# Will this change to a Trainium2 kernel pass its check?

The kernel runs 3 model parts in a row (gpt2xl, stablelm, starcoder3) on the 8 cores of one Trainium2 chip. It is written with Tile and Bass and kept as a source tree under src/, which a build step joins into one file. The check builds it, runs it in the instruction-level simulator with the race detector on, and compares the outputs with a reference. The source before the change passes.

## The change

~~~diff
--- a/src/schedule.py
+++ b/src/schedule.py
@@ -84,9 +84,10 @@
     exchanges.send_y0(m, x)
 def ahead(m, x):
     low, high = m.bank[0:4], m.bank[4:8]
-    block(m, x, 5, high, lambda s: project3.load(m, s))
+    block(m, x, 5, high)
     with section(m, "ahead") as s:
         ready = ahead2.hidden(m, s, m.bank[0:3])
+        project3.load(m, s, ready[0])
         first = ahead2.down(m, s, 0, (m.bank[3], m.bank[4]), ready)
         second = ahead2.down(m, s, 1, (m.bank[5], m.bank[6]), ready)
         first(s)
@@ -95,9 +96,9 @@
         second(s)
     enter3.gather_parts(m, x, 1)
     block(m, x, 2, low, lambda s: (enter3.selectors(m, s), down2.select(m, s, m.hid2, slice(64, 192))))
-    m.todo.add(hidden2.units(m, m.bank[5:8]))
+    block(m, x, 3, high)
+    m.todo.add(hidden2.units(m, m.bank[5:8]) + down2.units(m, (m.bank[7], m.bank[5], m.bank[6])))
 def starcoder3_enter(m, x):
-    low, high = m.bank[0:4], m.bank[4:8]
     with section(m, "rows3") as s:
         mark = enter3.sums(m, s, m.bank[4])
         m.todo.fill(s)
@@ -110,23 +111,35 @@
         m.todo.flush(s)
     project3.scatter(m, x)
     down2.scatter_a(m, x)
-    block(m, x, 3, high)
-    block(m, x, 4, low)
+    block(m, x, 4, m.bank[0:4])
+    with section(m, "finish_b") as s:
+        keys3.load(m, s, m.V3, "v_past")
+        weights(m, s, [(m.wo3, "starcoder3_w_o")])
+        m.todo.fill(s, 5)
+        finish.run(m, s, (2, 3, 4, 5), m.bank[0:4], c1.CHUNKS)
+        m.todo.fill(s, 3)
+        m.todo.flush(s)
+    exchanges.gather_rest(m, x)
+    with section(m, "own3") as s:
+        m.todo.fill(s, 3)
+        enter3.own_columns(m, s)
+        m.stream.load(s, m.bo3w, [(m.bo3w, m.ins["starcoder3_b_o"][None, :].partition_broadcast(24))])
+    down2.scatter_b(m, x, 0)
+    with section(m, "down2") as s:
+        m.todo.fill(s)
+        m.todo.flush(s)
+    down2.scatter_b(m, x, 1)
 def starcoder3_attend(m, x):
     past, new = m.bank[1:3], m.bank[3]
     with section(m, "scores3") as s:
-        turned = rotary3.key(m, s)
-        q = rotary3.query(m, s, m.bank[0])
-        keys3.load(m, s, m.V3, "v_past", q)
-        weights(m, s, [(m.wo3, "starcoder3_w_o")])
-        m.todo.fill(s)
-        views, marks = scores3.past_scores(m, s, q, past)
-        m.todo.fill(s)
-        new_mark = scores3.new_scores(m, s, rotary3.key_columns(m, s, m.bank[4], turned), new)
-        m.todo.fill(s)
-        m.todo.flush(s)
         m.act.tick(m.nc.scalar.activation(m.warm, m.minus_half, mybir.ActivationFunctionType.Exp))
         s.last(m.act, m.warm, m.minus_half)
+        turned = rotary3.key(m, s)
+        views, marks = scores3.past_scores(m, s, rotary3.query(m, s, m.bank[0]), past)
+        new_mark = scores3.new_scores(m, s, rotary3.key_columns(m, s, m.bank[4], turned), new)
+        m.sp.wait(new_mark)
+    exchanges.store_y0(m)
+    exchanges.store_rest(m)
     with section(m, "values3") as s:
         mark = scores3.minus_max(m, s, views, marks, new_mark, new, past, m.bank[0])
         warm.keep(m, s, m.bank[5], 3)
@@ -134,31 +147,16 @@
         warm.keep(m, s, m.bank[5], 2)
         values3.run(m, s, marks, m.bank[4], m.bank[0])
     values3.gather(m, x)
-    with section(m, "finish_b") as s:
-        m.todo.fill(s, 2)
-        finish.run(m, s, (2, 3, 4, 5), m.bank[0:4], c1.CHUNKS)
-        m.todo.fill(s, 3)
-    exchanges.gather_rest(m, x)
-    exchanges.store_y0(m)
 def starcoder3_leave(m, x):
-    m.todo.add(down2.units(m, (m.bank[5], m.bank[6], m.bank[7])))
-    for n in range(2):
-        with section(m, f"down2_{n}") as s:
-            if not n:
-                enter3.own_columns(m, s)
-                m.stream.load(s, m.bo3w, [(m.bo3w, m.ins["starcoder3_b_o"][None, :].partition_broadcast(24))])
-            m.todo.fill(s, 2)
-            m.todo.flush(s)
-        down2.scatter_b(m, x, n)
+    with section(m, "finish2") as s:
+        down2.finish(m, s, m.bank[0])
+        warm.keep(m, s, m.bank[5], 8)
+    down2.send(m, x)
     with section(m, "output3") as s:
         output3.run(m, s, m.bank[4])
     output3.gather(m, x)
-    with section(m, "finish2") as s:
-        down2.finish(m, s, m.bank[0])
-    down2.send(m, x)
-    exchanges.store_rest(m)
+    down2.store(m)
     output3.store(m)
-    down2.store(m)
 def phase(m, sems, outs, *stages):
     with exchange.opened(m, outs, sems) as cc:
         x = exchange.Phase(m, cc)
--- a/src/starcoder3/project.py
+++ b/src/starcoder3/project.py
@@ -1,8 +1,8 @@
 from src.common import gemm
 from src.starcoder3 import config as c
-def load(m, s):
+def load(m, s, *after):
     short = [m.ins["starcoder3_" + n].rearrange("(g p j) n -> p g (j n)", g=6, j=4) for n in ("w_k", "w_v")]
-    ready = m.stream.load(s, m.w3s, [(m.w3s[:, i].rearrange("p (g j) n -> p g (j n)", j=4), w) for i, w in enumerate(short)])
+    ready = m.stream.load(s, m.w3s, [(m.w3s[:, i].rearrange("p (g j) n -> p g (j n)", j=4), w) for i, w in enumerate(short)], *after)
     w_q = m.ins["starcoder3_w_q"].rearrange("(g p j) n -> p g j n", g=6, j=4)
     m.stream.load(s, m.w3, [(m.w3[:, 4 * g:4 * g + 4, 0:384], w_q[:, g]) for g in range(6)])
     copied = key_value_weights(m, s, ready)
~~~

## Review

The change moves section finish_b, the down2 units and their scatters before starcoder3_attend, and moves load calls, among them project3.load (w3s, w3 and b3w) and the loads of V3, wo3 and bo3w. The hunks start near line 84 of src/schedule.py. Which sections, banks and tiles do the unchanged functions around the hunks use?

~~~text
$ cat -n src/schedule.py | sed -n '60,139p'
60	        weights(m, s, [(m.wd2, "stablelm_w_down")], mark)
61	        hidden2.up_weights(m, s)
62	        down2.load_selectors(m, s)
63	    with section(m, "up1") as s:
64	        up.run(m, s, 1, m.bank[0:4], ((0, 1, 2, 3), (4, 5, 6)), loads_of_the_next)
65	def block(m, x, b, banks, before=None):
66	    with section(m, f"down{b}") as s:
67	        if before:
68	            before(s)
69	        down.run(m, s, b, banks)
70	    exchanges.scatter_part(m, x, b)
71	def gpt2xl_down(m, x):
72	    low, high = m.bank[0:4], m.bank[4:8]
73	    block(m, x, 0, high)
74	    block(m, x, 1, low)
75	    with section(m, "up0") as s:
76	        up.run(m, s, 0, high, [(f,) for f in range(4)])
77	        mark = finish.run(m, s, (0, 1), low, c2.STATS, enter2.statistics(m, s))
78	        centred = enter2.centre(m, s, mark)
79	        down2.residual(m, s, centred[0])
80	        down2.select(m, s, m.hidA, slice(0, 64))
81	        up.run(m, s, 0, high, [(f,) for f in range(4, 7)])
82	        enter2.turn(m, s, centred, low[0])
83	    enter2.gather(m, x)
84	    exchanges.send_y0(m, x)
85	def ahead(m, x):
86	    low, high = m.bank[0:4], m.bank[4:8]
87	    block(m, x, 5, high, lambda s: project3.load(m, s))
88	    with section(m, "ahead") as s:
89	        ready = ahead2.hidden(m, s, m.bank[0:3])
90	        first = ahead2.down(m, s, 0, (m.bank[3], m.bank[4]), ready)
91	        second = ahead2.down(m, s, 1, (m.bank[5], m.bank[6]), ready)
92	        first(s)
93	    enter3.gather_parts(m, x, 0)
94	    with section(m, "ahead_b") as s:
95	        second(s)
96	    enter3.gather_parts(m, x, 1)
97	    block(m, x, 2, low, lambda s: (enter3.selectors(m, s), down2.select(m, s, m.hid2, slice(64, 192))))
98	    m.todo.add(hidden2.units(m, m.bank[5:8]))
99	def starcoder3_enter(m, x):
100	    low, high = m.bank[0:4], m.bank[4:8]
101	    with section(m, "rows3") as s:
102	        mark = enter3.sums(m, s, m.bank[4])
103	        m.todo.fill(s)
104	        mark = enter3.spread(m, s, mark, m.bank[0])
105	        m.todo.fill(s)
106	        mark = enter3.centre(m, s, mark, m.bank[0])
107	        h3 = enter3.turn(m, s, mark, m.bank[1])
108	        m.todo.fill(s)
109	        project3.run(m, s, h3, m.bank[2])
110	        m.todo.flush(s)
111	    project3.scatter(m, x)
112	    down2.scatter_a(m, x)
113	    block(m, x, 3, high)
114	    block(m, x, 4, low)
115	def starcoder3_attend(m, x):
116	    past, new = m.bank[1:3], m.bank[3]
117	    with section(m, "scores3") as s:
118	        turned = rotary3.key(m, s)
119	        q = rotary3.query(m, s, m.bank[0])
120	        keys3.load(m, s, m.V3, "v_past", q)
121	        weights(m, s, [(m.wo3, "starcoder3_w_o")])
122	        m.todo.fill(s)
123	        views, marks = scores3.past_scores(m, s, q, past)
124	        m.todo.fill(s)
125	        new_mark = scores3.new_scores(m, s, rotary3.key_columns(m, s, m.bank[4], turned), new)
126	        m.todo.fill(s)
127	        m.todo.flush(s)
128	        m.act.tick(m.nc.scalar.activation(m.warm, m.minus_half, mybir.ActivationFunctionType.Exp))
129	        s.last(m.act, m.warm, m.minus_half)
130	    with section(m, "values3") as s:
131	        mark = scores3.minus_max(m, s, views, marks, new_mark, new, past, m.bank[0])
132	        warm.keep(m, s, m.bank[5], 3)
133	        marks = scores3.exponentials(m, s, views, mark, new, past)
134	        warm.keep(m, s, m.bank[5], 2)
135	        values3.run(m, s, marks, m.bank[4], m.bank[0])
136	    values3.gather(m, x)
137	    with section(m, "finish_b") as s:
138	        m.todo.fill(s, 2)
139	        finish.run(m, s, (2, 3, 4, 5), m.bank[0:4], c1.CHUNKS)
~~~

Lines 85 to 135 show that V3 and wo3 loaded in scores3 after q, and w3s before down block 5; the diff shows V3 and wo3 loading in finish_b and w3s after ready[0]. At which addresses do V3, wo3, w3, w3s, bo3w and the finish tiles lie?

~~~text
$ grep -rnE 'V3|wo3|\bw3s?\b|bo3w|hid2|wd2|base|offset|\bat\(|overlay|arena' src
src/main.py:4:from src.common.arena import Arena
src/main.py:20:    m = SimpleNamespace(tc=tc, nc=nc, outs=[o[:, :] for o in outs], arena=Arena(nc), pid=None)
src/main.py:22:    m.bank = m.arena.bank
src/starcoder3/output.py:10:    pairs = [(one, m.x3own), (one, m.bo3w)] + [(m.mixc[:, h, :], m.wo3[:, h, :]) for h in range(24)]
src/starcoder3/values.py:17:            nc.tensor.matmul(out[:, cols], m.V3[:, a, j, :], m.P3[:, j, cols], start=j == 0, stop=False)
src/starcoder3/values.py:23:    s.last(m.pe, m.V3, m.vnb, mix.f32)
src/starcoder3/project.py:5:    ready = m.stream.load(s, m.w3s, [(m.w3s[:, i].rearrange("p (g j) n -> p g (j n)", j=4), w) for i, w in enumerate(short)])
src/starcoder3/project.py:7:    m.stream.load(s, m.w3, [(m.w3[:, 4 * g:4 * g + 4, 0:384], w_q[:, g]) for g in range(6)])
src/starcoder3/project.py:15:        mark = m.pool.tick(m.nc.gpsimd.tensor_copy(m.w3[:, :, 384 + 32 * i:416 + 32 * i], m.w3s[:, i]))
src/starcoder3/project.py:16:    s.last(m.pool, m.w3, m.w3s)
src/starcoder3/project.py:19:    pairs = [(m.ident[0:24, 0:24], m.b3w)] + [(m.h3T[:, k, :], m.w3[:, k, :]) for k in range(c.KT)]
src/starcoder3/constants.py:13:    nc.gpsimd.affine_select(m.mask3, m.mask3, [[0, 2], [-1, 3], [0, 12]], ALU.is_equal, NEVER, base=0, channel_multiplier=1)
src/starcoder3/constants.py:19:        nc.gpsimd.affine_select(half, half, [[-8, 8], [-1, 8]], ALU.is_equal, 0.0, base=0, channel_multiplier=1)
src/starcoder3/plan.py:1:from src.common.arena import BF16, F32
src/starcoder3/plan.py:4:    p = m.arena.place
src/starcoder3/plan.py:7:    m.V3 = p("V3", "B", 3584, [128, c.PAIRS, c.NJ, 128])
src/starcoder3/plan.py:8:    m.w3 = p("w3", "B", 0, [128, c.KT, 448])
src/starcoder3/plan.py:9:    m.w3s = p("w3s", "E", 13312, [128, 2, c.KT, 32])
src/starcoder3/plan.py:13:    m.wo3 = p("wo3", "B", 21504, [128, c.KT, 384])
src/starcoder3/plan.py:21:    m.arena.whole[m.x3w.tensor.name] = m.x3w
src/starcoder3/plan.py:54:    m.bo3w = p("bo3w", "C", 5632, [24, 384])
src/schedule.py:60:        weights(m, s, [(m.wd2, "stablelm_w_down")], mark)
src/schedule.py:97:    block(m, x, 2, low, lambda s: (enter3.selectors(m, s), down2.select(m, s, m.hid2, slice(64, 192))))
src/schedule.py:120:        keys3.load(m, s, m.V3, "v_past", q)
src/schedule.py:121:        weights(m, s, [(m.wo3, "starcoder3_w_o")])
src/schedule.py:149:                m.stream.load(s, m.bo3w, [(m.bo3w, m.ins["starcoder3_b_o"][None, :].partition_broadcast(24))])
src/common/arena.py:24:        self.base = (nc.sbuf_base + 31) // 32 * 32
src/common/arena.py:34:        t = self.nc.alloc_sbuf_tensor_at(name, list(shape), dtype, offset=self.base + start)[:]
src/common/lines.py:26:            self.ends.setdefault(name, [self.m.arena.whole[name], {}])[1][line.name] = (line, line.n)
src/common/tables.py:1:from src.common.arena import BF16, F32
src/common/tables.py:4:    p = m.arena.place
src/common/consts.py:7:    g.affine_select(m.ident, m.ident, [[-1, 128]], ALU.is_equal, 0.0, base=0, channel_multiplier=1)
src/common/consts.py:9:    g.affine_select(m.mask_qk, m.mask_qk, [[-1, 128]], ALU.is_ge, NEVER, base=0, channel_multiplier=1)
src/common/consts.py:11:    g.affine_select(m.mask_kq, m.mask_kq, [[1, 128]], ALU.is_ge, NEVER, base=0, channel_multiplier=-1)
src/common/consts.py:37:    nc.gpsimd.affine_select(stage, stage, [[-16, 8], [-1, 16]], ALU.is_equal, 0.0, base=0, channel_multiplier=1)
src/build.py:3:The modules import each other as usual, by full path: "from src.common.arena import place", "from src.common import arena".
src/build.py:89:            self.edits.append((n.lineno, n.col_offset, n.end_col_offset, new))
src/build.py:95:                self.edit(n.lineno, n.col_offset, n.id, new)
src/build.py:103:                        self.edits.append((a.lineno, a.col_offset, a.end_col_offset, f"{a.name} as {self.prefix}{short}"))
src/build.py:105:                        self.edits.append((a.lineno, a.col_offset, a.end_col_offset, f"{a.name}, {short} as {self.prefix}{short}"))
(57 lines in all)
~~~

src/starcoder3/plan.py lines 7 to 13 place V3 at B 3584, w3 at B 0, wo3 at B 21504 and w3s at E 13312; line 54 places bo3w at C 5632; finish tiles did not appear. Following those placements: which tiles of all plans lie in regions B, C and E at which starts and shapes?

~~~text
$ grep -rnE 'p\("[A-Za-z0-9_]+", "[BE]"|"C", (4|5|6)[0-9]{3}|p\(f"|"[BE]",|(KT|PAIRS|NJ|FT|CHUNKS|STATS)\b.* = |place\(' src
src/main.py:23:    tables.place(m)
src/main.py:24:    plan1.place(m)
src/main.py:25:    plan2.place(m)
src/main.py:26:    plan3.place(m)
src/starcoder3/config.py:2:KT = 24
src/starcoder3/config.py:4:PAIRS, NJ = 6, 11
src/starcoder3/plan.py:3:def place(m):
src/starcoder3/plan.py:6:    m.Kn = p("Kn", "E", 0, [128, c.PAIRS, c.NJ, 128])
src/starcoder3/plan.py:7:    m.V3 = p("V3", "B", 3584, [128, c.PAIRS, c.NJ, 128])
src/starcoder3/plan.py:8:    m.w3 = p("w3", "B", 0, [128, c.KT, 448])
src/starcoder3/plan.py:9:    m.w3s = p("w3s", "E", 13312, [128, 2, c.KT, 32])
src/starcoder3/plan.py:10:    m.b3w = p("b3w", "E", 13312, [24, 448])
src/starcoder3/plan.py:13:    m.wo3 = p("wo3", "B", 21504, [128, c.KT, 384])
src/starcoder3/plan.py:29:    m.q3 = p("q3", "B", 0, [24, 448], F32)
src/starcoder3/plan.py:30:    m.q3low = p("q3low", "B", 1792, [24, 448], F32)
src/starcoder3/plan.py:35:    m.mixall = p("mixall", "B", 41504, [128, 8, 72])
src/starcoder3/plan.py:36:    m.turn = [p(f"turn{i}", "D", 13824 + 512 * i, [72, 128], F32) for i in range(2)]
src/starcoder3/plan.py:37:    m.turn += [p(f"turn{i}", "D", 12800 + i * 1024, [3, 256], F32) for i in (2, 3)]
src/starcoder3/plan.py:43:    m.mx3 = [p(f"mx3{i}", "D", 18368 + 160 * i, [128, 72]) for i in range(3)]
src/starcoder3/plan.py:52:    m.y3 = p("y3", "C", 4096, [24, 384])
src/starcoder3/plan.py:53:    m.x3own = p("x3own", "C", 4864, [24, 384])
src/starcoder3/plan.py:54:    m.bo3w = p("bo3w", "C", 5632, [24, 384])
src/starcoder3/plan.py:55:    m.mixc = p("mixc", "C", 6400, [128, 24, 24])
src/common/arena.py:28:    def place(self, name, zone, at, shape, dtype=BF16):
src/common/tables.py:3:def place(m):
src/build.py:20:    return SRC.parent / (module.replace(".", "/") + ".py")
src/build.py:47:        self.prefix = "" if name == "src.main" else name.removeprefix("src.").replace(".", "_") + "__"
src/build.py:181:    def place(name):
src/build.py:186:                place(x)
src/build.py:191:            place(name)
src/build.py:195:        where.append((len(out), name.replace(".", "/") + ".py"))
src/gpt2xl/down.py:4:    nc, at, hid, hid6 = m.nc, 128 * (c.place(b) % 3), m.hid[c.place(b) // 3], m.hid6[c.place(b) // 3]
src/gpt2xl/config.py:3:KT = 13
src/gpt2xl/config.py:7:FT = 7
src/gpt2xl/config.py:8:CHUNKS = [(n * 400, 400) for n in range(4)]
src/gpt2xl/config.py:9:OCHUNKS = [(0, 448), (448, 448), (896, 448), (1344, 256)]
src/gpt2xl/config.py:12:def place(b):
src/gpt2xl/exchanges.py:4:        lo = 16 * c.place(3 * half + blocks[0])
src/gpt2xl/plan.py:3:def place(m):
src/gpt2xl/plan.py:5:    m.hT = [p(f"hT{h}", "D", h * 9984, [128, c.KT, c.HALF]) for h in range(2)]
(81 lines in all)
~~~

The last grep placed Kn at E 0 and w3s at E 13312, q3 and q3low at B 0 and 1792, and mixall at B 41504, but it was cut before the stablelm plan. Line 60 of src/schedule.py loads m.wd2 from stablelm_w_down. Where does src/stablelm/plan.py place its tiles, and which of them lie in B, C or E under V3, wo3, w3s and bo3w?

~~~text
$ cat -n src/stablelm/plan.py | sed -n '1,60p'
1	from src.common.arena import F32
2	from src.stablelm import config as c
3	def place(m):
4	    p = m.arena.place
5	    m.wg = p("wg", "C", 0, [128, c.KT, 640])
6	    m.wu = p("wu", "C", 20480, [128, c.KT, 640])
7	    m.wgu = p("wgu", "C", 40960, [128, c.KT, 128])
8	    m.wd2 = p("wd2", "A", 0, [128, c.FT, c.D])
9	    m.sel = p("sel", "G", 14976, [96, c.NA + c.NB])
10	    m.xhatl = p("xhatl", "E", 8192, [96, c.D])
11	    m.gained = p("gained", "E", 12288, [128, 256], F32)
12	    m.h1own = [p(f"h1own{j}", "G", 13952 + 512 * j, [128, c.KT, 16]) for j in range(2)]
13	    m.h1T = p("h1T", "E", 0, [128, 16, 256])
14	    m.siluA = p("siluA", "G", 5376, [128, c.FT, c.NA], F32)
15	    m.hidA = p("hidA", "F", 11136, [128, c.FT, c.NA])
16	    m.partA = [p(f"partA{n}", "F", 2048 * n, [64, c.D // 2]) for n in range(2)]
17	    m.recvA = p("recvA", "F", 12672, [64, c.D])
18	    m.hid2 = p("hid2", "G", 5376, [128, c.FT, c.NB])
19	    m.silu = [p(f"silu{i}", "G", 6912 + 512 * i, [128, c.NB], F32) for i in range(2)]
20	    m.part2 = [p(f"part2{n}", "B", 2048 * n, [128, 1024]) for n in range(2)]
21	    m.recvB = p("recvB", "E", 8192, [128, c.D])
22	    m.y1 = p("y1own", "C", 0, [24, c.D])
23	    m.st2 = p("st2", "K", 1824, [96, 5, 6], F32)
24	    m.mv2 = p("mv2", "K", 2272, [96, 4], F32)
~~~

src/stablelm/plan.py line 20 puts part2[1] at B 2048 with 1024 BF16 columns, so it reaches B 4096 and covers the first 512 bytes of V3 at B 3584; line 21 puts recvB at E 8192, inside Kn at E 0. Following down2.units, scatter_b, finish and send from the diff: who writes and reads part2 and recvB in src/stablelm/down.py?

~~~text
$ cat -n src/stablelm/down.py | sed -n '1,80p'
1	from functools import partial
2	import ml_dtypes
3	import numpy as np
4	from concourse import bass, mybir
5	from src.common import flip, gemm
6	from src.common.consts import rows_of
7	from src.stablelm import config as c
8	ALU = mybir.AluOpType
9	OWN = slice(64, 96)
10	def load_selectors(m, s):
11	    table = np.zeros((8, 32, c.NA + c.NB), np.float32)
12	    for r in range(8):
13	        for a in range(16):
14	            table[r, a, 16 * r + a if r < 4 else 64 + 16 * r + a] = 1
15	            if r < 4:
16	                table[r, 16 + a, 64 + 16 * r + a] = 1
17	    t = m.nc.inline_tensor(table.astype(ml_dtypes.bfloat16), "t_selectors")
18	    m.stream.load(s, m.sel, [(m.sel[OWN, :], t[bass.ds(m.pid, 1)].rearrange("r p n -> (r p) n"))])
19	def residual(m, s, ready):
20	    m.pool.wait(ready)
21	    m.pool.tick(m.nc.gpsimd.tensor_copy(m.wd2[OWN, 5, 0:c.DIN], m.y0[OWN, :]))
22	    m.pool.tick(m.nc.gpsimd.tensor_copy(m.wd2[OWN, 5, c.DIN:c.D], m.y0[OWN, 0:c.D - c.DIN]))
23	    s.last(m.pool, m.wd2, m.y0)
24	def select(m, s, hid, cols):
25	    mark = m.pool.tick(m.nc.gpsimd.tensor_copy(hid[OWN, 5, :], m.sel[OWN, cols]))
26	    s.last(m.pool, hid, m.sel)
27	    return mark
28	def chunk(m, n, bank, s):
29	    m.todo.flush(s)
30	    a, ps = 512 * n, bank.f32[:, 0:512]
31	    pairs = [(m.hid2[0:c.drows(f), f, :], m.wd2[0:c.drows(f), f, a:a + 512]) for f in range(c.FT)]
32	    mark = gemm.chain(m, s, ps, bank, pairs, later={4: m.silu_free[0], 5: m.silu_free[1]})
33	    return lambda s: flip.copied(m, s, (m.dve, m.act)[n % 2], m.part2[n // 2][:, a % 1024:a % 1024 + 512], ps, mark, bank)
34	def units(m, banks):
35	    return [partial(chunk, m, n, banks[n % len(banks)]) for n in range(4)]
36	def scatter_a(m, x):
37	    x.scatter("R (S a) n -> S (R a) n", *((m.recvA[:, 1024 * n:1024 * n + 1024], m.partA[n]) for n in range(2)))
38	def scatter_b(m, x, n):
39	    x.scatter("R (S a) n -> S (R a) n", (m.recvB[:, 1024 * n:1024 * n + 1024], m.part2[n]))
40	def finish(m, s, bank):
41	    m.pe.wait(*bank.freed)
42	    for k, (lhsT, src) in enumerate(((m.pick8[0:64, 16:48], m.recvA), (rows_of(m, 8, 32), m.recvB))):
43	        for g in range(4):
44	            inst = m.nc.tensor.matmul(bank.f32[32 * g:32 * g + 32, :], lhsT, src[:, 512 * g:512 * g + 512], start=not k, stop=k == 1,
45	                                      tile_position=(0, 32 * g))
46	    mark = m.pe.tick(inst)
47	    s.last(m.pe, m.pick, m.pick8, m.recvA, m.recvB, bank.f32)
48	    marks = [flip.copied(m, s, (m.dve, m.act)[g % 2], m.y1[:, 512 * g:512 * g + 512], bank.f32[32 * g:32 * g + 24, :], mark, bank)
49	             for g in range(4)]
50	    bank.freed = tuple(marks)
51	def send(m, x):
52	    x.gather("R a n -> S (R a) n", (m.y1a, m.y1[0:8, :]), (m.y1b, m.y1[8:24, :]))
53	def store(m):
54	    for to, src in ((0, m.y1a), (64, m.y1b[64:128, :]), (128, m.y1b[0:64, :])):
55	        m.nc.sync.dma_start(m.outs[1][to:to + 64, :], src, cond=m.pid == 0, max_dma_last_dim=2048)
~~~

Line 33 of src/stablelm/down.py writes part2[1] for n 2 and 3, the second half at B 3072 to 4096, and line 39 scatters part2 into recvB, which lies inside Kn. Where are Kn, V3 and recvB loaded or read, and where do arena.whole and the ends that guard overlapping tiles occur in src?

~~~text
$ grep -rnE 'Kn\b|keys3|def (load|last|keep|wait|tick|scatter|gather|section|settle|reuse|claim)\b|arena\.|\.ends|V3|part2|recvB' src
src/main.py:22:    m.bank = m.arena.bank
src/starcoder3/output.py:13:def gather(m, x):
src/starcoder3/values.py:17:            nc.tensor.matmul(out[:, cols], m.V3[:, a, j, :], m.P3[:, j, cols], start=j == 0, stop=False)
src/starcoder3/values.py:23:    s.last(m.pe, m.V3, m.vnb, mix.f32)
src/starcoder3/values.py:25:def gather(m, x):
src/starcoder3/project.py:3:def load(m, s):
src/starcoder3/project.py:22:def scatter(m, x):
src/starcoder3/plan.py:4:    p = m.arena.place
src/starcoder3/plan.py:6:    m.Kn = p("Kn", "E", 0, [128, c.PAIRS, c.NJ, 128])
src/starcoder3/plan.py:7:    m.V3 = p("V3", "B", 3584, [128, c.PAIRS, c.NJ, 128])
src/starcoder3/plan.py:21:    m.arena.whole[m.x3w.tensor.name] = m.x3w
src/starcoder3/keys.py:3:def load(m, s, dst, name, *after):
src/starcoder3/keys.py:8:    flat, out = (t.rearrange("p a j e -> p (a j) e") for t in (m.Kn, m.KT3))
src/starcoder3/keys.py:15:        s.last(m.pe, bank.f32, m.Kn, m.ident)
src/schedule.py:14:from src.starcoder3 import keys as keys3
src/schedule.py:49:        keys3.load(m, s, m.Kn, "k_past", m.pe.mark())
src/schedule.py:57:        keys3.turn(m, s, m.bank[2:6])
src/schedule.py:120:        keys3.load(m, s, m.V3, "v_past", q)
src/schedule.py:179:    phase(m, 15, [*m.recv[2:6], m.p16, m.p8, m.q72, m.kn, m.vn, m.mixall, m.recvA, m.recvB, m.y0rest, m.y1a, m.y1b, m.y2],
src/common/warm.py:1:def keep(m, s, bank, n, *ready):
src/common/lines.py:6:    def tick(self, inst):
src/common/lines.py:10:    def wait(self, *marks):
src/common/lines.py:18:    def settle(self):
src/common/lines.py:22:        self.m, self.ends, self.serial = m, {}, serial
src/common/lines.py:23:    def last(self, line, *tensors):
src/common/lines.py:26:            self.ends.setdefault(name, [self.m.arena.whole[name], {}])[1][line.name] = (line, line.n)
src/common/lines.py:28:        for t, by in self.ends.values():
src/common/lines.py:35:def section(m, name):
src/common/stream.py:8:    def load(self, s, dst, parts, *after, reads=(), by=None):
src/common/tables.py:4:    p = m.arena.place
src/common/exchange.py:10:    def gather(self, pattern, *sends, **sizes):
src/common/exchange.py:12:    def scatter(self, pattern, *sends, **sizes):
src/build.py:158:def load(name):
src/gpt2xl/front.py:5:         "V3 v3 L V4 v4 B0 l V5 v5 B1 B2").split()
src/gpt2xl/head24.py:31:def gather(m, x):
src/gpt2xl/plan.py:4:    p = m.arena.place
src/stablelm/down.py:33:    return lambda s: flip.copied(m, s, (m.dve, m.act)[n % 2], m.part2[n // 2][:, a % 1024:a % 1024 + 512], ps, mark, bank)
src/stablelm/down.py:39:    x.scatter("R (S a) n -> S (R a) n", (m.recvB[:, 1024 * n:1024 * n + 1024], m.part2[n]))
src/stablelm/down.py:42:    for k, (lhsT, src) in enumerate(((m.pick8[0:64, 16:48], m.recvA), (rows_of(m, 8, 32), m.recvB))):
src/stablelm/down.py:47:    s.last(m.pe, m.pick, m.pick8, m.recvA, m.recvB, bank.f32)
(44 lines in all)
~~~

Kn is loaded at line 49 of src/schedule.py and turned at line 57 by keys3.turn, so V3, with values.py lines 17 to 23 as reader, is the nearer concern; the guard is s.ends in src/common/lines.py lines 22 to 35. What does a section's end make a tile's next user wait for, and what does it do for overlapping tiles?

~~~text
$ cat -n src/common/lines.py | sed -n '1,60p'
1	from contextlib import contextmanager
2	class Line:
3	    def __init__(self, m, name, engine, step=1):
4	        self.name, self.e, self.sem, self.step = name, engine, m.tc.alloc_semaphore("line_" + name), step
5	        self.n, self.seen, self.part = 0, {}, None
6	    def tick(self, inst):
7	        inst.then_inc(self.sem, self.step)
8	        self.n += self.step
9	        return self, self.n, self.part
10	    def wait(self, *marks):
11	        for mark in marks:
12	            if mark is None or mark[2] != self.part or self.seen.get(mark[0].name, 0) >= mark[1]:
13	                continue
14	            self.seen[mark[0].name] = mark[1]
15	            self.e.wait_ge(mark[0].sem, mark[1])
16	    def mark(self):
17	        return self, self.n, self.part
18	    def settle(self):
19	        self.wait(self.mark())
20	class Section:
21	    def __init__(self, m, serial):
22	        self.m, self.ends, self.serial = m, {}, serial
23	    def last(self, line, *tensors):
24	        for t in tensors:
25	            name = t.tensor.name
26	            self.ends.setdefault(name, [self.m.arena.whole[name], {}])[1][line.name] = (line, line.n)
27	    def fill(self, done):
28	        for t, by in self.ends.values():
29	            for line, n in by.values():
30	                done.setdefault((line.sem, n), []).append(t)
31	        for line in self.m.lines:
32	            if line.n:
33	                done.setdefault((line.sem, line.n), [])
34	@contextmanager
35	def section(m, name):
36	    done, s = {}, Section(m, m.sections)
37	    m.sections += 1
38	    for line in m.lines:
39	        line.n, line.seen, line.part = 0, {}, s.serial
40	    with m.tc.tile_critical(name=name, done=done):
41	        yield s
42	        s.fill(done)
43	def make(m):
44	    nc = m.nc
45	    m.sections = 0
46	    m.pe, m.act, m.dve, m.pool, m.sp = (
47	        Line(m, n, e) for n, e in (("pe", nc.tensor), ("act", nc.scalar), ("dve", nc.vector), ("pool", nc.gpsimd), ("sp", nc.sync)))
48	    m.lines = [m.pe, m.act, m.dve, m.pool, m.sp]
~~~

src/common/lines.py shows that a section opens tile_critical with done, a map from semaphore count to whole tiles, and that lines 38 to 39 restart counts; it has no overlap rule itself. In lib/concourse, where is tile_critical defined, and what reports a read of bytes that another tensor overwrote?

~~~text
$ grep -rnE 'def tile_critical|def alloc_sbuf_tensor_at|another tensor|stale|overwritten|clobber|overlapp?(s|ing)? .*(tensor|tile|alloc|race)|[Uu]ninitiali[sz]ed read|class .*(Race|Uninit|Stale)|owner' lib/concourse
(library or docs, not printed)
~~~

The lib grep pointed to tile_critical at lib/concourse/tile_rust.pyi line 849 and to race classes in lib/concourse/race_detector.pyi. Reading from line 849: is a critical section ordered against other sections by tile or by bytes, so that a V3 load and a later part2[1] copy are ordered?

~~~text
$ cat -n lib/concourse/tile_rust.pyi | sed -n '845,924p'
(library or docs, not printed)
~~~

The stub at lines 849 to 855 shows a signature with done among its arguments and no rule on bytes, so that question stays unanswered by it. In docs, what is said of done in tile_critical and of tensors placed over the same bytes?

~~~text
$ grep -rnE 'tile_critical|done=|\bdone\b.*(semaphore|map|dict)|alloc_sbuf_tensor_at|same (bytes|addresses|memory)|overlapping|another tensor|other tensor|unwritten|uninitiali[sz]ed' docs
(library or docs, not printed)
~~~

docs/trainium-docs/programming-models/02-tile.md states at line 118 that the instructions inside a section's body get no waits of Tile's on one another, and at line 154, for sections with done=, that accesses to tensors which alloc_sbuf_tensor_at put on shared bytes under different names are ordered at section edges and outside bodies (a tensor with a self-built SBTensorHandle is excepted). So it matters in which section chunks 2 and 3 copy. How many units does hidden2.units give, what do fill and flush run, and over which pairs and blocks does values3 read V3?

~~~text
$ grep -rnE 'def (units|fill|flush|add)\b|self\.(todo|units|pending|late|left|queue|work|jobs|rest|after)|return \[partial|for [aj],? ?.* in .*(PAIRS|NJ|range\(c\.)|V3\[|(FT|NB|NA|KT|GATES?|PAIRS, NJ) = |FT, |m\.w3?\.?dst|(dst|src)\[.*(rearrange|a, j)' src
src/starcoder3/config.py:2:KT = 24
src/starcoder3/config.py:4:PAIRS, NJ = 6, 11
src/starcoder3/values.py:9:    pairs = [(m.ones, m.P3[:, j, :]) for j in range(c.NJ)] + [(m.ones[0:3, :], m.pnew)]
src/starcoder3/values.py:14:    for a in range(c.PAIRS):
src/starcoder3/values.py:16:        for j in range(c.NJ):
src/starcoder3/values.py:17:            nc.tensor.matmul(out[:, cols], m.V3[:, a, j, :], m.P3[:, j, cols], start=j == 0, stop=False)
src/starcoder3/scores.py:14:            for a in range(c.PAIRS):
src/starcoder3/keys.py:5:    parts = [(dst[:, 3 * g:3 * g + 3, :, :].rearrange("p t j e -> p t (j e)"), src[:, g, :, :]) for g in range(2)]
src/common/backlog.py:4:        self.units, self.late = deque(), None
src/common/backlog.py:5:    def add(self, units):
src/common/backlog.py:6:        self.units += units
src/common/backlog.py:7:    def fill(self, s, n=1):
src/common/backlog.py:8:        for _ in range(min(n, len(self.units))):
src/common/backlog.py:9:            follow = self.units.popleft()(s)
src/common/backlog.py:11:            self.late = follow
src/common/backlog.py:12:    def flush(self, s):
src/common/backlog.py:13:        if self.late:
src/common/backlog.py:14:            self.late(s)
src/common/backlog.py:15:        self.late = None
src/common/lines.py:27:    def fill(self, done):
src/common/stream.py:20:    parts = [(dst[:, 0:n, :], src[0:n * 128, :].rearrange("(k p) n -> p k n", p=128))]
src/gpt2xl/config.py:3:KT = 13
src/gpt2xl/config.py:7:FT = 7
src/stablelm/down.py:34:def units(m, banks):
src/stablelm/down.py:35:    return [partial(chunk, m, n, banks[n % len(banks)]) for n in range(4)]
src/stablelm/config.py:2:NA, NB = 64, 128
src/stablelm/config.py:3:KT = 16
src/stablelm/config.py:5:FT = 6
src/stablelm/plan.py:8:    m.wd2 = p("wd2", "A", 0, [128, c.FT, c.D])
src/stablelm/plan.py:14:    m.siluA = p("siluA", "G", 5376, [128, c.FT, c.NA], F32)
src/stablelm/plan.py:15:    m.hidA = p("hidA", "F", 11136, [128, c.FT, c.NA])
src/stablelm/plan.py:18:    m.hid2 = p("hid2", "G", 5376, [128, c.FT, c.NB])
src/stablelm/hidden.py:14:def units(m, banks):
src/stablelm/hidden.py:16:    return [partial(chain, m, f, up, banks[n % len(banks)]) for n, (f, up) in enumerate(chains)]
~~~

src/common/backlog.py line 7 defaults fill to one unit; values.py lines 14 to 17 read V3 for pair and block index 0, and keys.py line 5 loads both; the length of chains in hidden.py was not shown. The remaining question is the symptom: does any file of lib/concourse report a read of bytes last written through another tensor?

~~~text
$ grep -rnE '(last|previously|since) (written|wrote|overwritten)|(written|wrote|overwrote).*(other|another|different|alias).*(tensor|tile|name)|(now|belongs? to|holds?) (another|a different|other).*(tensor|tile)|read.*(unwritten|never written|not written|uninit)|class \w*(Read|Uninit|Stale|Memory|Poison)\w*(Error|Exception|RaceCondition)' lib/concourse
(library or docs, not printed)
~~~

The last search had a malformed pattern and returned no lines, so whether the simulator names a read of overwritten bytes stays open. The overlap is settled by src/starcoder3/plan.py line 7, src/stablelm/plan.py line 20, src/stablelm/down.py lines 33 and 39 and src/starcoder3/values.py line 17. Does the check stop at that read, or only at the comparison?

## Verdict

1. The change loads V3 at the head of finish_b and then runs down2 chunks and both scatter_b steps before starcoder3_attend. Before, V3 loaded in scores3 and values3 read it before starcoder3_leave added down2.units.
2. V3 starts at B 3584. part2[1] starts at B 2048 and has 1024 two-byte columns, so it ends at 4096: 512 bytes of V3, pair 0, blocks 0 and 1, are shared.
3. down.py line 33 copies chunk 3 into columns 512 to 1023, B 3072 to 4096. The new order likely places this in section down2, after the V3 load; hidden2's unit count was not read. values.py lines 14 to 17 later read V3[:, 0, 0] and V3[:, 0, 1], now part2 data.
4. Had the V3 load come between chunk 3's copy and scatter_b(1), it would spoil what scatter_b(1) sends.
5. A data race weighs less: by 02-tile.md line 154, with done= and for tensors placed under different names without a self-built SBTensorHandle, Tile orders aliases at section edges, and the two writes likely lie in different sections.
6. recvB lies inside Kn, but schedule.py lines 49 and 57 load and turn Kn earlier, so that is likely harmless. The later w3s load, PSUM banks and queue order stay open and weigh less.
7. The read of V3 meets bytes that are now part2[1]'s. Bad read weighs most; wrong values is the alternative if the simulator does not track this.

Forecast: bad read.

## The check

~~~text
tile_stack_gpt2xl_stablelm_starcoder3.py: 46 modules, 1821 lines
E   concourse.bass_interp.WorkerFailure: Worker process crashed during simulation: 1 (exit code 1), 2 (exit code 1), 3 (exit code 1), 4 (exit code 1), 5 (exit code 1), 6 (exit code 1), 7 (exit code 1), 8 (exit code 1)
E   Worker 1 raised RuntimeError: Attempt to read data for sbuf tensor timed_kernel/V3_218 (id: 131) accessed memory that's potentially conflicting with
E     - timed_kernel/part21_211 (debug: Some(OpDebugInfo(OpDebugInfoData { op_name: None, tensorizer_id: None, filename: Some("tile_stack_gpt2xl_stablelm_starcoder3.py"), lineno: Some(37), bass_funcname: Some("common_arena__Arena.place"), kernel_name: Some("test_tile_stack_gpt2xl_stablelm_starcoder3:timed_kernel"), 
E    [len(self.mem_ids) = 182]
E   caused by RuntimeError: in instruction I-3600: OpDebugInfo(OpDebugInfoData { op_name: None, tensorizer_id: None, filename: Some("tile_stack_gpt2xl_stablelm_starcoder3.py"), lineno: Some(1418), bass_funcname: Some("starcoder3_values__run"), kernel_name: Some("test_tile_stack_gpt2xl_stablelm_starcoder3:timed_kernel"), 
E   (The other workers' errors are in this exception's `raised`, and on stderr.)
1 failed
~~~

## Finding the cause

The simulator does track it: the read of V3 in starcoder3 values run meets bytes last written through part21. V3 holds 6*11*128*2 = 16896 bytes, so a start at B 4096 would end at 20992, below wo3 at 21504. Which tiles of the gpt2xl plan lie in zone B, in particular between 20480 and 20992?

~~~text
$ grep -rnE '"[BE]"' src/gpt2xl
src/gpt2xl/front.py:61:                    half = int(step[0] == "B")
src/gpt2xl/plan.py:9:    m.wqk = [p(f"wqk{i}", "E", 3328 * i, [128, c.KT, 128]) for i in range(3)]
src/gpt2xl/plan.py:10:    m.wv = p("wv", "E", 9984, [128, c.KT, 192])
src/gpt2xl/plan.py:11:    m.w24 = p("w24", "E", 14976, [128, c.KT, 192])
src/gpt2xl/plan.py:29:    m.wup = p("wup", "B", 0, [128, c.KT, c.FF])
src/gpt2xl/plan.py:30:    m.wdn = p("wdn", "B", 21504, [128, 6, c.D])
src/gpt2xl/plan.py:31:    m.wdn6 = p("wdn6", "B", 40704, [128, 400])
~~~

The read error settles the V3 and part21 overlap; the same finish_b section also carries the early V3 and wo3 loads. Which tiles do src/stablelm and the remaining starcoder3 and common plans place in zone B, so that the list of neighbours of a moved V3 is complete?

~~~text
$ grep -rnE '"B"' src
src/starcoder3/plan.py:7:    m.V3 = p("V3", "B", 3584, [128, c.PAIRS, c.NJ, 128])
src/starcoder3/plan.py:8:    m.w3 = p("w3", "B", 0, [128, c.KT, 448])
src/starcoder3/plan.py:13:    m.wo3 = p("wo3", "B", 21504, [128, c.KT, 384])
src/starcoder3/plan.py:29:    m.q3 = p("q3", "B", 0, [24, 448], F32)
src/starcoder3/plan.py:30:    m.q3low = p("q3low", "B", 1792, [24, 448], F32)
src/starcoder3/plan.py:35:    m.mixall = p("mixall", "B", 41504, [128, 8, 72])
src/gpt2xl/front.py:61:                    half = int(step[0] == "B")
src/gpt2xl/plan.py:29:    m.wup = p("wup", "B", 0, [128, c.KT, c.FF])
src/gpt2xl/plan.py:30:    m.wdn = p("wdn", "B", 21504, [128, 6, c.D])
src/gpt2xl/plan.py:31:    m.wdn6 = p("wdn6", "B", 40704, [128, 400])
src/stablelm/plan.py:20:    m.part2 = [p(f"part2{n}", "B", 2048 * n, [128, 1024]) for n in range(2)]
~~~

The grep over src lists zone B completely: wup at 0, wdn at 21504, wdn6 at 40704, w3 at 0, q3, q3low, wo3, mixall and part2. After V3 at 3584, no tile starts before 21504. The change also moves enter3.own_columns (into a new section own3) and the down2 scatters earlier; where do the remaining starcoder3 tiles of plan.py lie?

~~~text
$ cat -n src/starcoder3/plan.py | sed -n '1,60p'
1	from src.common.arena import BF16, F32
2	from src.starcoder3 import config as c
3	def place(m):
4	    p = m.arena.place
5	    m.KT3 = p("KT3", "A", 24576, [128, c.PAIRS, c.NJ, 128])
6	    m.Kn = p("Kn", "E", 0, [128, c.PAIRS, c.NJ, 128])
7	    m.V3 = p("V3", "B", 3584, [128, c.PAIRS, c.NJ, 128])
8	    m.w3 = p("w3", "B", 0, [128, c.KT, 448])
9	    m.w3s = p("w3s", "E", 13312, [128, 2, c.KT, 32])
10	    m.b3w = p("b3w", "E", 13312, [24, 448])
11	    m.p16 = p("p16", "D", 12800, [128, c.DIN])
12	    m.p8 = p("p8", "D", 16896, [128, c.DIN // 2])
13	    m.wo3 = p("wo3", "B", 21504, [128, c.KT, 384])
14	    m.gb3 = p("gb3", "K", 1408, [128, 12, 4])
15	    m.stage3 = p("stage3", "H", 1024, [12, 512])
16	    m.pick8 = p("pick8", "K", 3808, [128, 48])
17	    enter(m, p)
18	    attention(m, p)
19	def enter(m, p):
20	    m.x3w = m.nc.dram_tensor("x3w", [c.T, c.D], BF16)[:, :]
21	    m.arena.whole[m.x3w.tensor.name] = m.x3w
22	    m.x3 = p("x3", "D", 12800, [128, 512])
23	    m.xhat3 = p("xhat3", "D", 13824, [128, 512])
24	    m.gained3 = p("gained3", "D", 14848, [128, c.KT, 24], F32)
25	    m.h3T = p("h3T", "D", 17152, [128, c.KT, 24])
26	    m.spread = [p("spread0", "G", 13952, [128, 2, 128], F32), p("spread1", "D", 18944, [128, 2, 128], F32)]
27	    m.st3 = p("st3", "K", 1952, [128, 6], F32)
28	    m.mv3 = p("mv3", "K", 2272, [128, 4], F32)
29	    m.q3 = p("q3", "B", 0, [24, 448], F32)
30	    m.q3low = p("q3low", "B", 1792, [24, 448], F32)
31	def attention(m, p):
32	    m.q72 = p("q72", "F", 16768, [72, 128], F32)
33	    m.kn = p("kn", "F", 17280, [3, 256], F32)
34	    m.vn = p("vn", "F", 18304, [3, 256], F32)
35	    m.mixall = p("mixall", "B", 41504, [128, 8, 72])
36	    m.turn = [p(f"turn{i}", "D", 13824 + 512 * i, [72, 128], F32) for i in range(2)]
37	    m.turn += [p(f"turn{i}", "D", 12800 + i * 1024, [3, 256], F32) for i in (2, 3)]
38	    m.qr = p("qr", "D", 16896, [72, 128])
39	    m.kr = p("kr", "D", 17152, [3, 256])
40	    m.vnb = p("vnb", "D", 17664, [3, 256])
41	    m.kT3 = p("kT3", "D", 18176, [128, 2, 3])
42	    m.qT3 = p("qT3", "D", 18208, [128, 72])
43	    m.mx3 = [p(f"mx3{i}", "D", 18368 + 160 * i, [128, 72]) for i in range(3)]
44	    m.P3 = p("P3", "G", 0, [128, c.NJ, c.NS])
45	    m.pnew = p("pnew", "G", 1600, [3, 72])
46	    m.mixT3 = p("mixT3", "G", 1760, [128, 72])
47	    m.rs = p("rs", "G", 1920, [128, 72], F32)
48	    m.snb = p("snb", "G", 2208, [3, 72])
49	    m.diag = p("diag", "G", 2368, [72, 72])
50	    m.neg72 = p("neg72", "G", 2528, [72, 1], F32)
51	    m.y3low = p("y3low", "H", 3712, [24, 384], F32)
52	    m.y3 = p("y3", "C", 4096, [24, 384])
53	    m.x3own = p("x3own", "C", 4864, [24, 384])
54	    m.bo3w = p("bo3w", "C", 5632, [24, 384])
55	    m.mixc = p("mixc", "C", 6400, [128, 24, 24])
56	    m.cosb = p("cosb", "K", 3040, [72, 64])
57	    m.sinb = p("sinb", "K", 3168, [72, 64])
58	    m.ss = p("ss", "K", 3296, [72, 2, 64], F32)
59	    m.mask3 = p("mask3", "K", 3904, [3, 2, 3, 12])
~~~

The count of hidden2 units was still unseen, and it decides in which section the chunks of down2 write part2 and whether own3 writes over stablelm weights in zone C too early. How many chains does src/stablelm/hidden.py give, and which tiles do they read?

~~~text
$ cat -n src/stablelm/hidden.py | sed -n '1,45p'
1	from functools import partial
2	from concourse import mybir
3	from src.common import gemm
4	from src.common.stream import tiled
5	from src.stablelm import config as c
6	ACT = mybir.ActivationFunctionType
7	ALU = mybir.AluOpType
8	def gate_weights(m, s):
9	    m.stream.load(s, m.wg, tiled(m.wg, m.ins["stablelm_w_gate"][:, 0:640]))
10	def up_weights(m, s):
11	    g, u = m.ins["stablelm_w_gate"], m.ins["stablelm_w_up"]
12	    m.stream.load(s, m.wu, tiled(m.wu, u[:, 0:640]))
13	    m.stream.load(s, m.wgu, tiled(m.wgu[:, :, 0:64], g[:, 640:704]) + tiled(m.wgu[:, :, 64:128], u[:, 640:704]))
14	def units(m, banks):
15	    chains = [(f, up) for f in range(c.FT) for up in (False, True)][:2 * c.FT - 1]
16	    return [partial(chain, m, f, up, banks[n % len(banks)]) for n, (f, up) in enumerate(chains)]
17	def chain(m, f, up, bank, s):
18	    w, cols = (m.wgu, slice(0, 128)) if f == 5 else (m.wu if up else m.wg, slice(128 * f, 128 * f + 128))
19	    ps, tmp, r = bank.f32[:, 0:c.NB], m.silu[f % 2], c.frows(f)
20	    mark = gemm.chain(m, s, ps, bank, [(w[:, k, cols], m.h1T[:, 4:12, 16 * k:16 * k + 16]) for k in range(c.KT)])
21	    def follow(s):
22	        if not up:
23	            m.act.wait(mark, *m.silu_free[f % 2])
24	            m.silu_ready[f % 2] = m.act.tick(m.nc.scalar.activation(tmp[0:r, :], ps[0:r, :], ACT.Silu))
25	            bank.freed = (m.silu_ready[f % 2],)
26	            s.last(m.act, bank.f32, tmp)
27	        if up or f == 5:
28	            m.dve.wait(mark, m.silu_ready[f % 2])
29	            for here, there in ((slice(0, 64), slice(64, 128)), (slice(64, 128), slice(0, 64))):
30	                inst = m.nc.vector.tensor_tensor(m.hid2[0:r, f, there], tmp[0:r, here], ps[128 - r:128, here], ALU.mult)
31	            d = m.dve.tick(inst)
32	            bank.freed, m.silu_free[f % 2] = (d,), (d,)
33	            s.last(m.dve, bank.f32, tmp, m.hid2)
34	    return follow
~~~

The V3 load lost its argument q in the change, and the same file holds the Kn turn. What does src/starcoder3/keys.py load wait for, and which bytes of the destination does it write?

~~~text
$ cat -n src/starcoder3/keys.py | sed -n '1,25p'
1	from src.common import flip
2	from src.starcoder3 import config as c
3	def load(m, s, dst, name, *after):
4	    src = m.ins["starcoder3_" + name].rearrange("t g (p j) e -> p g t (j e)", j=c.NJ)
5	    parts = [(dst[:, 3 * g:3 * g + 3, :, :].rearrange("p t j e -> p t (j e)"), src[:, g, :, :]) for g in range(2)]
6	    return m.stream.load(s, dst, parts, *after)
7	def turn(m, s, banks):
8	    flat, out = (t.rearrange("p a j e -> p (a j) e") for t in (m.Kn, m.KT3))
9	    for n in range(9):
10	        bank, w = banks[n % len(banks)], min(8, 66 - 8 * n)
11	        m.pe.wait(*bank.freed)
12	        for i in range(w):
13	            inst = m.nc.tensor.transpose(bank.bf16[:, 128 * i:128 * i + 128], flat[:, 8 * n + i, :], m.ident)
14	        mark = m.pe.tick(inst)
15	        s.last(m.pe, bank.f32, m.Kn, m.ident)
16	        dst = out[:, 8 * n:8 * n + w, :].rearrange("p a e -> p (a e)")
17	        flip.copied(m, s, (m.dve, m.act)[n % 2], dst, bank.bf16[:, 0:128 * w], mark, bank)
~~~

The printed error names V3_218 and part21_211 for worker 1; the other workers' errors are said to be on stderr. Do the other lines of check.log name a second tile pair, or the same V3 and part21 pair for each worker?

~~~text
$ grep -rnE 'Attempt to read|conflicting|^E? *- timed_kernel|RaceCondition|SemaphoreRace' check.log
34:RuntimeError: Attempt to read data for sbuf tensor timed_kernel/V3_218 (id: 131) accessed memory that's potentially conflicting with
54:RuntimeError: Attempt to read data for sbuf tensor timed_kernel/V3_218 (id: 131) accessed memory that's potentially conflicting with
74:RuntimeError: Attempt to read data for sbuf tensor timed_kernel/V3_218 (id: 131) accessed memory that's potentially conflicting with
94:RuntimeError: Attempt to read data for sbuf tensor timed_kernel/V3_218 (id: 131) accessed memory that's potentially conflicting with
114:RuntimeError: Attempt to read data for sbuf tensor timed_kernel/V3_218 (id: 131) accessed memory that's potentially conflicting with
134:RuntimeError: Attempt to read data for sbuf tensor timed_kernel/V3_218 (id: 131) accessed memory that's potentially conflicting with
154:RuntimeError: Attempt to read data for sbuf tensor timed_kernel/V3_218 (id: 131) accessed memory that's potentially conflicting with
174:RuntimeError: Attempt to read data for sbuf tensor timed_kernel/V3_218 (id: 131) accessed memory that's potentially conflicting with
191:E   Worker 1 raised RuntimeError: Attempt to read data for sbuf tensor timed_kernel/V3_218 (id: 131) accessed memory that's potentially conflicting with
192:E     - timed_kernel/part21_211 (debug: Some(OpDebugInfo(OpDebugInfoData { op_name: None, tensorizer_id: None, filename: Some("tile_stack_gpt2xl_stablelm_starcoder3.py"), lineno: Some(37), bass_funcname: Some("common_arena__Arena.place"), kernel_name: Some("test_tile_stack_gpt2xl_
~~~

The listing of check.log has the read of V3 in eight RuntimeError lines before the summary and names part21 once, under worker 1; hidden.py line 15 gives 2*6-1 = 11 chains and keys.py line 5 loads the whole of V3. Does V3 at B 4096, clear of part2[1] and below wo3 at 21504, let the changed kernel pass?

The message names a read of V3 in starcoder3 values run that meets bytes last written through part21. src/starcoder3/plan.py line 7 starts V3 at B 3584; src/stablelm/plan.py line 20 gives part2[1] B 2048 to 4096, so 512 bytes are shared. The change loads V3 in finish_b. The queue holds 11 hidden2 units and 4 chunks; rows3 takes 3 and finish_b 8, so the 11 hidden2 units end there, own3 takes chunks 0 to 2 and down2 takes chunk 3. That chunk's copy (src/stablelm/down.py line 33) writes B 3072 to 4096 after the load, and values.py line 17 then reads V3[:, 0, 0]. Before, V3's readers ran before these chunks. The keys3.load line moved into finish_b, together with the down2 chunks moved before values3, set it off.

~~~diff
--- a/src/starcoder3/plan.py
+++ b/src/starcoder3/plan.py
@@ -4,7 +4,7 @@
     p = m.arena.place
     m.KT3 = p("KT3", "A", 24576, [128, c.PAIRS, c.NJ, 128])
     m.Kn = p("Kn", "E", 0, [128, c.PAIRS, c.NJ, 128])
-    m.V3 = p("V3", "B", 3584, [128, c.PAIRS, c.NJ, 128])
+    m.V3 = p("V3", "B", 4096, [128, c.PAIRS, c.NJ, 128])
     m.w3 = p("w3", "B", 0, [128, c.KT, 448])
     m.w3s = p("w3s", "E", 13312, [128, 2, c.KT, 32])
     m.b3w = p("b3w", "E", 13312, [24, 448])
~~~

The kernel likely passes: V3 then spans B 4096 to 20992, past part2[1] and below wo3 at 21504, and the grep of zone B shows the other tiles under it to be wup and w3, whose uses likely end before finish_b. No second tile pair was named in the lines of check.log listed.

~~~text
tile_stack_gpt2xl_stablelm_starcoder3.py: 46 modules, 1821 lines
Relative error of output 0 in the simulator: 3.959e-03
Relative error of output 1 in the simulator: 5.808e-03
Relative error of output 2 in the simulator: 6.412e-03
1 passed
~~~

## Why

The change loads V3 in section finish_b and runs the down2 chunks before values3. With V3 at B 3584 (src/starcoder3/plan.py) and part2[1] at B 2048 to 4096 (src/stablelm/plan.py), 512 bytes per partition were shared. By the unit counts, chunk 3 falls in section down2, where its copy (src/stablelm/down.py line 33) overwrites the start of V3 before src/starcoder3/values.py reads it. Worker 1's message reported a read of V3 conflicting with part21. Moving V3 alone to B 4096, with the new order kept, passed; no run restored the old load or chunk position alone.

In these runs, shared bytes held while V3's reads came before chunk 3's copy; with that copy between V3's load and its reads, shared bytes failed and separate bytes held.

Read before the verdict: src/schedule.py:60-139, src/stablelm/plan.py:1-60, src/stablelm/down.py:1-80, src/common/lines.py:1-60, lib/concourse/tile_rust.pyi:845-924.
